# Will this change to a Trainium2 kernel pass its check?

The kernel runs 3 model parts in a row (loftr, wavlm, wan) on the 8 cores of one Trainium2 chip. It is written with Tile and Bass and kept as a source tree under src/, which a build step joins into one file. The check builds it, runs it in the instruction-level simulator with the race detector on, and compares the outputs with a reference. The source before the change passes.

## The change

~~~diff
--- a/src/common/stream.py
+++ b/src/common/stream.py
@@ -24,10 +24,10 @@
         lane.up(engine.dma_start(out=dst, in_=src), 16)
         lane.holds(holds, at=lane.n)
         return lane, lane.n
-    def halves(self, key, dst, w, parts=2):
+    def halves(self, key, dst, w, parts=2, only=None):
         src = weight_view(w)
         kt = src.shape[1]
-        for i in range(parts):
+        for i in range(parts) if only is None else [only]:
             rows = slice(i * kt // parts, (i + 1) * kt // parts)
             self.at[(*key, i)] = self.load(dst[:, rows, :], src[:, rows, :], dst)
 def weight_view(w):
--- a/src/loftr/front.py
+++ b/src/loftr/front.py
@@ -26,9 +26,9 @@
     s.small.up(nc.scalar.dma_start(out=t["l_bv"][0:1, :], in_=ins["loftr_b_v"].unsqueeze(0)), 16)
     s.small.holds(t["l_bias"], t["l_bv"], t["l_vrows"])
     s.rows.holds(t["l_vrows"])
-def later_loads(s, t, ins, names):
+def later_loads(s, t, ins, names, only=None):
     for name in names:
-        s.halves(("l", name), t["l_w" + name.lstrip("m")], ins["loftr_w_" + name])
+        s.halves(("l", name), t["l_w" + name.lstrip("m")], ins["loftr_w_" + name], only=only)
 def tokens_in(h, s, k, t):
     nc, pe, dve = h.nc, h.pe, h.dve
     bank = h.bank[0]
--- a/src/schedule.py
+++ b/src/schedule.py
@@ -43,13 +43,15 @@
     x.scatter((l["l_got"][:, :], l["l_send"][:, :]), pattern=ROWS)
     with s.block(h, "stream_loftr_o", gate=l["l_got"]):
         loftr_front.later_loads(s, l, ins, ("o",))
+        loftr_front.later_loads(s, l, ins, ("mup",), only=0)
     loftr.queries(h, k, l)
     loftr.prefix(h, k, l)
     x.scatter((l["l_pab"][:, :], l["l_pre"][:, :]), pattern=ROWS)
     loftr.inside(h, k, l)
     wan.mem_columns(h, k, n)
     with s.block(h, "stream_wavlm", gate=l["l_pab"], small=[s.late, s.bias]):
-        loftr_front.later_loads(s, l, ins, ("mup", "mdown"))
+        loftr_front.later_loads(s, l, ins, ("mup",), only=1)
+        loftr_front.later_loads(s, l, ins, ("mdown",))
         wavlm_loads.bias_loads(s.bias, nc.sync, w, ins)
         wavlm_loads.loads(s, w, ins, ("k", "v", "q"))
         wavlm_loads.small_loads(h, s.late, nc.sync, k, w, ins)
@@ -58,12 +60,14 @@
     loftr.feed_forward(h, k, l)
     with s.block(h, "stream_wavlm_o"):
         wavlm_loads.loads(s, w, ins, ("o",))
+        wan_loads.slot_columns(h, s, n, ins)
     wavlm.project(h, s, k, w, l["l_y"], l["l_y"][:, :, 0:NA])
     window(x, w)
     loftr.rows_out(h, k, l)
     wan.keep_warm(h, k, 10)
+    wavlm.attention(h, k, w)
     wavlm.vector_table(h, k, w)
-    wavlm.attention(h, k, w, l["l_y"], l["l_y"][:, :, 0:NA])
+    wavlm.close_attention(h, k, w, l["l_y"], l["l_y"][:, :, 0:NA])
     with s.block(h, "stream_mod", gate=w["w_vn"], small=[s.late]):
         wan_loads.late_small(h, s.late, nc.sync, n, ins)
         wan_loads.mod_columns(s, n, ins, 0)
@@ -74,9 +78,8 @@
     wan.modulation(h, k, n)
     x.gather((n["n_modg"][:, :].rearrange("p (r c) -> p r c", r=8), n["n_msend"][:, :]), stream="mod")
     y0.send(x, l["l_ynat"], w["w_xg1"][:, :, :, :])
-    with s.block(h, "stream_slots", gate=w["w_xg1"]):
-        wan_loads.slot_columns(h, s, n, ins)
-        wan_loads.square(s, n, ins, "cq", range(0, 1))
+    with s.block(h, "stream_cq0", gate=w["w_xg1"]):
+        wan_loads.square(s, n, ins, "cq", range(0, 2))
     wavlm.feed_forward(h, k, w)
     x.scatter(*((flat(w[f"w_parts{c}"]), flat(w[f"w_part{c}"])) for c in range(2)))
     wan.rope_tables(h, k, n)
@@ -84,14 +87,14 @@
     wan.fold(h, n, range(0, 3))
     wan.keep_warm(h, k, 8)
     with s.block(h, "stream_cq2", gate=w["w_parts1"]):
-        wan_loads.square(s, n, ins, "cq", range(1, 2))
+        wan_loads.square(s, n, ins, "cq", range(2, 4))
     wavlm.finish(h, k, w)
     wan.input_norm(h, k, n, w)
     x.gather((flat(n["n_ng"]), flat3(n["n_wn"])))
     wan.fold(h, n, range(3, 6))
     wan.keep_warm(h, k, 12)
-    with s.block(h, "stream_cq3", gate=n["n_ng"]):
-        wan_loads.square(s, n, ins, "cq", range(2, 4))
+    with s.block(h, "stream_o", gate=n["n_ng"]):
+        wan_loads.square(s, n, ins, "o", range(0, 3))
     wan.queries_keys(h, k, n)
     x.gather((n["n_sg"][:, :], n["n_srow"][:, :]), pattern="R p f -> S (R p) f")
     x.after(n["n_sg"][:, :])
@@ -101,7 +104,8 @@
     wan.keep_warm(h, k, 6, bank=5)
     x.settle("quiet")
     with s.block(h, "stream_co", gate=n["n_sg"]):
-        wan_loads.square(s, n, ins, "o", range(0, 4))
+        wan_loads.square(s, n, ins, "o", range(3, 4))
+        wan_loads.square(s, n, ins, "co", range(0, 3))
     wan.self_attention(h, k, n)
     x.scatter((flat(n["n_recv"]), flat(n["n_send"])))
     wan.normal_keys(h, k, n)
@@ -110,7 +114,7 @@
     wan.zeros(h, n)
     wavlm.rows_out(h, k, w)
     with s.block(h, "stream_last", gate=n["n_recv"]):
-        wan_loads.square(s, n, ins, "co", range(0, 4))
+        wan_loads.square(s, n, ins, "co", range(3, 4))
     wan.token_stages(h, k, n, w)
     with s.block(h, "stream_ffn"):
         wan_loads.feed_forward(s, n, ins)
--- a/src/wan/plan.py
+++ b/src/wan/plan.py
@@ -16,7 +16,7 @@
     ("n_memT", [128, 12, 256], BF16, "W2", 27648),
     ("n_junk", [128, 1536], BF16, "AC", 33472),
     ("n_junk32", [128, 2, 3, 128], F32, "W2", 30720),
-    ("n_kvs2", [128, 2, 2, 192], BF16, "W1", 18432),
+    ("n_kvs2", [128, 2, 2, 192], BF16, "WM", 12288),
     ("n_kv2g", [128, 2, 2, 8, 192], BF16, "WM", 0),
     ("n_k2T", [128, 12, 256], BF16, "WM", 12288),
     ("n_modg", [128, 72], F32, "CK", 15456),
--- a/src/wavlm/close.py
+++ b/src/wavlm/close.py
@@ -15,8 +15,6 @@
     nc, pe, act, dve = h.nc, h.pe, h.act, h.dve
     bank = h.bank[2]
     matmul.bias_cols(nc, bank[:, 0:384], t["w_bias"][:, 3, :], k["pick64"], 6, N)
-    pe.wait(act, act.n)
-    pe.wait(dve, dve.n)
     done = pe.up(matmul.weight_cols(nc, bank, t["w_wo"], t["w_mixT"], range(KT), 6, N))
     dve.wait(pe, done)
     x1 = dve.up(nc.vector.tensor_tensor(t["w_x1"][:, :, :], bank[:, 0:384].rearrange("p (k n) -> p k n", n=N), x, ALU.add))
--- a/src/wavlm/layer.py
+++ b/src/wavlm/layer.py
@@ -21,16 +21,20 @@
         h.nc.gpsimd.memset(k["rows2"][:, :], 0.0)
         h.pool.up(h.nc.gpsimd.memset(t["w_qbd"][:, :, :, :], 0.0))
         h.pool.holds(t["w_qbd"], k["rows2"])
-def attention(h, k, t, src, view):
+def attention(h, k, t):
     with h.section("wavlm_attend"):
-        used = [*h.bank[0:5], *h.bank[6:8]]
         attend.window_attention(h, k, t)
+        h.pe.holds(*_names(t, "kg", "qbd", "pos", "p", "vn", "pT"), k["ident"], k["flip"], *h.bank[0:5])
+        h.act.holds(*_names(t, "p", "pT", "neg", "sum", "mixT"), *h.bank[0:5])
+        h.dve.holds(*_names(t, "p", "pT", "neg", "sum", "mixT"), *h.bank[0:5])
+def close_attention(h, k, t, src, view):
+    with h.section("wavlm_close"):
+        used = [h.bank[2], *h.bank[6:8]]
         close.project(h, k, t, view)
         h.table(GELU)
-        h.pe.holds(*_names(t, "kg", "qbd", "pos", "p", "vn", "pT", "mixT", "wo", "bias", "x1b", "sq"), *used)
-        h.pe.holds(*(k[n] for n in ("ident", "flip", "pick64", "ones")))
-        h.act.holds(*_names(t, "p", "pT", "neg", "sum", "mixT", "x1", "x1b", "c", "sq", "rs", "n"), k["vecs2"], *used)
-        h.dve.holds(*_names(t, "p", "pT", "neg", "sum", "mixT", "x1", "c", "rs", "n"), src, k["vecs2"], *used)
+        h.pe.holds(*_names(t, "mixT", "wo", "bias", "x1b", "sq"), k["pick64"], k["ones"], k["ident"], *used)
+        h.act.holds(*_names(t, "x1", "x1b", "c", "sq", "rs", "n"), k["vecs2"], *used)
+        h.dve.holds(*_names(t, "x1", "c", "rs", "n"), src, k["vecs2"], *used)
 def feed_forward(h, k, t):
     with h.section("wavlm_ffn"):
         bias = k["vecs2"][:, B_UP : B_UP + FF_TILES]
~~~

## Review

The change moves weight streams earlier, splits the WavLM attention from its closing projection, drops two waits of the PE and moves n_kvs2 from region W1 to WM at 12288. This read asks what the order of the whole schedule is in src/schedule.py before the change.

~~~text
$ cat -n src/schedule.py | sed -n '1,80p'
1	from src.common import consts
2	from src.common.arena import Arena, BF16
3	from src.common.exchange import ROWS, Exchange
4	from src.common.lanes import Hands, Lane
5	from src.common.root import Rows
6	from src.common.stream import Stream
7	from src.loftr import front as loftr_front
8	from src.loftr import layer as loftr
9	from src.loftr import plan as loftr_plan
10	from src.loftr.config import NA, NB
11	from src.wan import layer as wan
12	from src.wan import loads as wan_loads
13	from src.wan import plan as wan_plan
14	from src.wavlm import layer as wavlm
15	from src.wavlm import plan as wavlm_plan
16	from src.wavlm import qkv as wavlm_loads
17	from src.wavlm.exchange import window
18	def flat(t, pattern="p a b c -> p a (b c)"):
19	    return t[:, :, :, :].rearrange(pattern)
20	def flat3(t):
21	    return t[:, :, :].rearrange("p a b -> p (a b)")
22	def run(tc, ins, outs):
23	    nc = tc.nc
24	    arena = Arena(nc)
25	    h = Hands(tc)
26	    s = Stream(tc)
27	    x = Exchange(tc)
28	    s.small, s.rows, s.late, s.bias = (Lane(tc, None, n) for n in ("small", "rows", "late", "bias"))
29	    k = arena.plan(consts.ROWS)
30	    l, w, n = arena.plan(loftr_plan.ROWS), arena.plan(wavlm_plan.ROWS), arena.plan(wan_plan.ROWS)
31	    ins = {name: v[:] for name, v in ins.items()}
32	    ins["table"] = nc.inline_tensor(consts.table_data(), name="table_in")[:, :]
33	    ins["percore"] = nc.inline_tensor(consts.per_core_data().reshape(8 * 128, consts.PER_CORE), name="percore_in")[:, :]
34	    y0, y1 = Rows(nc, "y0_all", NA + NB, BF16), Rows(nc, "y1_all", NA, BF16)
35	    loftr.opening(h, s, k, l, ins)
36	    with s.block(h, "stream_loftr", small=[s.late, s.bias]):
37	        wan_loads.mem_rows(s, n, ins)
38	        wan_loads.cross_columns(s, n, ins)
39	        wan_loads.bias_rows(s.late, nc.sync, n, ins)
40	        for rows in (y0, y1):
41	            rows.clear(s.bias, nc.sync, k["zero"])
42	    wavlm.zeros(h, k, w)
43	    x.scatter((l["l_got"][:, :], l["l_send"][:, :]), pattern=ROWS)
44	    with s.block(h, "stream_loftr_o", gate=l["l_got"]):
45	        loftr_front.later_loads(s, l, ins, ("o",))
46	    loftr.queries(h, k, l)
47	    loftr.prefix(h, k, l)
48	    x.scatter((l["l_pab"][:, :], l["l_pre"][:, :]), pattern=ROWS)
49	    loftr.inside(h, k, l)
50	    wan.mem_columns(h, k, n)
51	    with s.block(h, "stream_wavlm", gate=l["l_pab"], small=[s.late, s.bias]):
52	        loftr_front.later_loads(s, l, ins, ("mup", "mdown"))
53	        wavlm_loads.bias_loads(s.bias, nc.sync, w, ins)
54	        wavlm_loads.loads(s, w, ins, ("k", "v", "q"))
55	        wavlm_loads.small_loads(h, s.late, nc.sync, k, w, ins)
56	        wan_loads.vector_rows(h, s.late, nc.sync, k["rows2"], ins)
57	    loftr.closing(h, k, l, n)
58	    loftr.feed_forward(h, k, l)
59	    with s.block(h, "stream_wavlm_o"):
60	        wavlm_loads.loads(s, w, ins, ("o",))
61	    wavlm.project(h, s, k, w, l["l_y"], l["l_y"][:, :, 0:NA])
62	    window(x, w)
63	    loftr.rows_out(h, k, l)
64	    wan.keep_warm(h, k, 10)
65	    wavlm.vector_table(h, k, w)
66	    wavlm.attention(h, k, w, l["l_y"], l["l_y"][:, :, 0:NA])
67	    with s.block(h, "stream_mod", gate=w["w_vn"], small=[s.late]):
68	        wan_loads.late_small(h, s.late, nc.sync, n, ins)
69	        wan_loads.mod_columns(s, n, ins, 0)
70	        wan_loads.mod_columns(s, n, ins, 1)
71	        wavlm_loads.ffn_loads(s, w, ins)
72	    x.gather(*((flat(w[f"w_xg{c}"]), flat3(w[f"w_nb{c}"])) for c in range(2)))
73	    wan.cond(h, k, n)
74	    wan.modulation(h, k, n)
75	    x.gather((n["n_modg"][:, :].rearrange("p (r c) -> p r c", r=8), n["n_msend"][:, :]), stream="mod")
76	    y0.send(x, l["l_ynat"], w["w_xg1"][:, :, :, :])
77	    with s.block(h, "stream_slots", gate=w["w_xg1"]):
78	        wan_loads.slot_columns(h, s, n, ins)
79	        wan_loads.square(s, n, ins, "cq", range(0, 1))
80	    wavlm.feed_forward(h, k, w)
~~~

Lines 43 to 80 of src/schedule.py showed the order up to the WavLM feed forward, with vector_table ahead of attention at lines 65 and 66. This read asks what order the rest of the schedule has, from line 80 on.

~~~text
$ cat -n src/schedule.py | sed -n '80,140p'
80	    wavlm.feed_forward(h, k, w)
81	    x.scatter(*((flat(w[f"w_parts{c}"]), flat(w[f"w_part{c}"])) for c in range(2)))
82	    wan.rope_tables(h, k, n)
83	    wan.spread(h, k, n)
84	    wan.fold(h, n, range(0, 3))
85	    wan.keep_warm(h, k, 8)
86	    with s.block(h, "stream_cq2", gate=w["w_parts1"]):
87	        wan_loads.square(s, n, ins, "cq", range(1, 2))
88	    wavlm.finish(h, k, w)
89	    wan.input_norm(h, k, n, w)
90	    x.gather((flat(n["n_ng"]), flat3(n["n_wn"])))
91	    wan.fold(h, n, range(3, 6))
92	    wan.keep_warm(h, k, 12)
93	    with s.block(h, "stream_cq3", gate=n["n_ng"]):
94	        wan_loads.square(s, n, ins, "cq", range(2, 4))
95	    wan.queries_keys(h, k, n)
96	    x.gather((n["n_sg"][:, :], n["n_srow"][:, :]), pattern="R p f -> S (R p) f")
97	    x.after(n["n_sg"][:, :])
98	    x.gather((n["n_kv2g"][:, :, :, :, :].rearrange("p t a r c -> p (t a) r c"), flat(n["n_kvs2"], "p t a c -> p (t a) c")),
99	             pattern="R p j c -> S p j R c", stream="quiet")
100	    wan.values_rope(h, k, n)
101	    wan.keep_warm(h, k, 6, bank=5)
102	    x.settle("quiet")
103	    with s.block(h, "stream_co", gate=n["n_sg"]):
104	        wan_loads.square(s, n, ins, "o", range(0, 4))
105	    wan.self_attention(h, k, n)
106	    x.scatter((flat(n["n_recv"]), flat(n["n_send"])))
107	    wan.normal_keys(h, k, n)
108	    wan.turn_keys(h, k, n)
109	    wan.keep_warm(h, k, 3)
110	    wan.zeros(h, n)
111	    wavlm.rows_out(h, k, w)
112	    with s.block(h, "stream_last", gate=n["n_recv"]):
113	        wan_loads.square(s, n, ins, "co", range(0, 4))
114	    wan.token_stages(h, k, n, w)
115	    with s.block(h, "stream_ffn"):
116	        wan_loads.feed_forward(s, n, ins)
117	    x.gather(*((flat(n[f"n_hg{c}"]), flat3(n[f"n_h3{c}"])) for c in range(4)))
118	    y1.send(x, w["w_ynat"], n["n_hg3"][:, :, :, :])
119	    gate = nc.sync.keepalive_nop([nc.sync.lower_ap(n["n_hg3"][:, :, :, :])])
120	    with tc.issue_after(gate.ins):
121	        y0.store(nc.sync, outs[0][0 : 8 * NA, :], 0, NA)
122	        y0.store(nc.sync, outs[0][8 * NA :, :], NA, NB)
123	        y1.store(nc.sync, outs[1][:, :])
124	    wan.keep_warm(h, k, 10)
125	    x.settle()
126	    wan.feed_forward(h, k, n)
127	    x.scatter(*((flat(n[f"n_parts{c}"]), flat(n[f"n_part{c}"])) for c in range(4)))
128	    wan.finish(h, k, n)
129	    yall = [n[f"n_yall{b}"] for b in range(2)]
130	    x.direct([y[:, :, :] for y in yall], lambda rank: [(y[:, rank, :], n[f"n_ynat{b}"][:, :]) for b, y in enumerate(yall)],
131	             lambda rank: [0], "root")
132	    x.finish()
133	    for b, y in enumerate(yall):
134	        dst = outs[2][:, b * 768 : b * 768 + 768].rearrange("(r p) f -> p r f", p=NA)
135	        (nc.sync, nc.scalar)[b].dma_start(out=dst, in_=y[:, :, :])
~~~

Lines 80 to 135 of src/schedule.py gave the rest of the order: n_kvs2 is gathered at line 98, and o, co and the feed-forward weights follow. This read asks at which region, offset and size each Wan tile lies in src/wan/plan.py.

~~~text
$ cat -n src/wan/plan.py | sed -n '1,80p'
1	from src.common.arena import BF16, F32
2	ROWS = [
3	    ("n_wmod", [128, 12, 1152], BF16, "W1", 36864),
4	    *((f"n_wo{q}", [128, 3, 1536], BF16, "W1", 9216 * q) for q in range(4)),
5	    *((f"n_wcq{q}", [128, 3, 1536], BF16, "W1", 36864 + 9216 * q) for q in range(4)),
6	    *((f"n_wco{q}", [128, 3, 1536], BF16, "W2", 9216 * q) for q in range(4)),
7	    ("n_wup", [128, 12, 560], BF16, "W1", 0),
8	    ("n_wdown", [112, 5, 1536], BF16, "W1", 13440),
9	    *((f"n_hg{c}", [128, 8, 3, 64], BF16, "W1", 36864 + 3072 * c) for c in range(4)),
10	    *((f"n_part{c}", [128, 8, 3, 64], BF16, "W1", 49152 + 3072 * c) for c in range(4)),
11	    *((f"n_parts{c}", [128, 8, 3, 64], BF16, "W1", 61440 + 3072 * c) for c in range(4)),
12	    ("n_raw", [128, 12, 3, 256], BF16, "W1", 0),
13	    ("n_wckv", [128, 12, 384], BF16, "WM", 18432),
14	    ("n_wf", [128, 6, 6, 128], BF16, "WF", 0),
15	    ("n_mem", [128, 2, 1536], BF16, "W2", 36864),
16	    ("n_memT", [128, 12, 256], BF16, "W2", 27648),
17	    ("n_junk", [128, 1536], BF16, "AC", 33472),
18	    ("n_junk32", [128, 2, 3, 128], F32, "W2", 30720),
19	    ("n_kvs2", [128, 2, 2, 192], BF16, "W1", 18432),
20	    ("n_kv2g", [128, 2, 2, 8, 192], BF16, "WM", 0),
21	    ("n_k2T", [128, 12, 256], BF16, "WM", 12288),
22	    ("n_modg", [128, 72], F32, "CK", 15456),
23	    ("n_mods", [128, 72], F32, "CK", 15744),
24	    ("n_sc", [128, 12], BF16, "CK", 16032),
25	    ("n_mod0", [128, 12], BF16, "CK", 16064),
26	    ("n_bslot", [128, 8], F32, "CK", 16096),
27	    ("n_btmp", [128, 6], F32, "CK", 16320),
28	    ("n_msend", [128, 9], F32, "CK", 16160),
29	    ("n_gg", [128, 12], F32, "CK", 16224),
30	    ("n_r2", [128, 2], F32, "CK", 16288),
31	    ("n_bias", [12, 4, 128], BF16, "CK", 7264),
32	    ("n_bckv", [1, 384], BF16, "CK", 5152),
33	    ("n_wn", [128, 6, 64], BF16, "AC", 29888),
34	    ("n_ng", [128, 8, 6, 64], BF16, "W2", 18432),
35	    ("n_csn", [128, 12, 64], BF16, "W1", 64512),
36	    ("n_dup", [128, 12, 128], BF16, "W2", 24576),
37	    ("n_cs", [128, 2, 768], BF16, "WM", 24576),
38	    ("n_kq", [128, 1792], BF16, "AC", 0),
39	    ("n_rot", [128, 1792], BF16, "AC", 3584),
40	    ("n_sqr", [128, 2, 512], BF16, "AC", 7168),
41	    ("n_t1", [128, 2, 512], BF16, "AC", 9216),
42	    ("n_t2", [128, 2, 512], BF16, "AC", 33472),
43	    ("n_rk", [128, 512], F32, "AC", 11264),
44	    ("n_p", [128, 3, 512], BF16, "AC", 13312),
45	    ("n_v", [128, 4, 256], BF16, "AC", 16384),
46	    ("n_pT", [128, 4, 768], BF16, "WM", 18432),
47	    ("n_srow", [1, 1024], BF16, "AC", 25280),
48	    ("n_sg", [8, 1024], BF16, "AC", 31424),
49	    ("n_neg", [128, 6], F32, "AC", 23296),
50	    ("n_tot", [128, 6], F32, "AC", 23328),
51	    ("n_rq", [128, 6], F32, "AC", 23360),
52	    ("n_send", [128, 8, 2, 64], BF16, "AC", 18432),
53	    ("n_recv", [128, 8, 2, 64], BF16, "AC", 20480),
54	    ("n_mixB", [128, 4, 64], BF16, "AC", 22784),
55	    ("n_x2", [128, 12, 64], F32, "W2", 36864),
56	    ("n_x2b", [128, 12, 64], BF16, "W2", 39936),
57	    ("n_x3", [128, 12, 64], F32, "W2", 41472),
58	    ("n_x3b", [128, 12, 64], BF16, "W2", 44544),
59	    ("n_q2p", [128, 6, 4, 64], BF16, "AC", 0),
60	    ("n_p2", [128, 6, 256], BF16, "AC", 3072),
61	    ("n_pT2", [128, 12, 128], BF16, "AC", 6144),
62	    ("n_cmix", [128, 12, 64], BF16, "AC", 9216),
63	    ("n_c", [128, 12, 64], F32, "AC", 10752),
64	    ("n_sq", [128, 12, 64], BF16, "AC", 13824),
65	    ("n_n", [128, 12, 64], BF16, "AC", 15360),
66	    *((f"n_h3{c}", [128, 3, 64], BF16, "AC", 16896 + 384 * c) for c in range(4)),
67	    ("n_rs", [128, 64], F32, "AC", 22528),
68	    ("n_hid", [112, 5, 512], BF16, "WM", 18432),
69	    ("n_y", [128, 12, 64], BF16, "AC", 0),
70	    ("n_ynat0", [64, 768], BF16, "AC", 3072),
71	    ("n_ynat1", [64, 768], BF16, "AC", 4608),
72	    ("n_yall0", [64, 8, 768], BF16, "WM", 0),
73	    ("n_yall1", [64, 8, 768], BF16, "AC", 6144),
74	]
~~~

src/wan/plan.py lines 4 to 38 showed n_kvs2 moving onto the first 1536 bytes of n_k2T, n_wcq3 on n_csn, n_wo0 and n_wo1 on n_raw, and n_wco2 on n_ng and n_dup. The plan sets fixed offsets. This read asks what the up, wait and holds methods of a lane do in src/common/lanes.py, which line 4 of src/schedule.py imports.

~~~text
$ cat -n src/common/lanes.py | sed -n '1,80p'
1	from contextlib import contextmanager
2	LN_EXP, GELU = "natural_log_exp_and_others", "gelu_apprx_tanh_and_others"
3	class Lane:
4	    def __init__(self, tc, engine, name):
5	        self.e, self.sem, self.n, self.held = engine, tc.alloc_semaphore(name), 0, []
6	    def up(self, ins, by=1):
7	        ins.then_inc(self.sem, by)
8	        self.n += by
9	        return self.n
10	    def then(self, ins):
11	        self.wait(self, self.up(ins))
12	        return self.n
13	    def wait(self, lane, count):
14	        if count:
15	            self.e.wait_ge(lane.sem, count)
16	    def holds(self, *tensors, at=None):
17	        self.held.append((at, [t[:] for t in tensors]))
18	class Hands:
19	    def __init__(self, tc):
20	        self.tc, self.nc = tc, tc.nc
21	        nc = tc.nc
22	        self.pe, self.act, self.dve, self.pool = (
23	            Lane(tc, e, n) for e, n in ((nc.tensor, "pe"), (nc.scalar, "act"), (nc.vector, "dve"), (nc.gpsimd, "pool"))
24	        )
25	        self.sp = Lane(tc, nc.sync, "sp")
26	        self.lanes = [self.pe, self.act, self.dve, self.pool, self.sp]
27	        self._me = {}
28	        self.bank = [nc.alloc_psum_tensor(f"bank{i}", [128, 512]) for i in range(8)]
29	    def me(self, engine):
30	        key = str(engine.engine)
31	        if key not in self._me:
32	            self._me[key] = engine.partition_id()
33	        return self._me[key]
34	    def table(self, name):
35	        self.nc.scalar.preload_act_table_set(name)
36	    @contextmanager
37	    def section(self, name, extra=()):
38	        done = {}
39	        lanes = [*self.lanes, *extra]
40	        for lane in lanes:
41	            lane.n, lane.held = 0, []
42	        with self.tc.tile_critical(name=name, done=done):
43	            yield
44	            for lane in lanes:
45	                assert lane.n or not lane.held, f"{name}: {lane.sem} holds tensors but never counts"
46	                if lane.n:
47	                    done[(lane.sem, lane.n)] = []
48	                for at, tensors in lane.held:
49	                    done.setdefault((lane.sem, at or lane.n), []).extend(tensors)
~~~

n_kvs2 is a source of the gather in line 98 of src/schedule.py. This read asks what gather, scatter, after and settle wait for and hold in src/common/exchange.py.

~~~text
$ cat -n src/common/exchange.py | sed -n '1,80p'
1	from contextlib import ExitStack
2	from src.common.direct import send_all
3	ALL = [list(range(8))]
4	RING = 8
5	GATHER, SCATTER, ROWS = "R p f -> S p R f", "R p S f -> S p R f", "R (S p) f -> S (R p) f"
6	class Exchange:
7	    def __init__(self, tc):
8	        self.tc, self.last, self.open, self.taken = tc, None, {}, 0
9	    def settle(self, stream=None):
10	        if stream in self.open:
11	            cc, slot, count, sources, _ = self.open.pop(stream)
12	            cc.wait_inc(slot, count, acquire_for_writing=sources, block_collective=True)
13	    def _take(self, slots, stream):
14	        self.settle(stream)
15	        self.taken += slots
16	        for other in [o for o, sends in self.open.items() if self.taken - sends[-1] > RING]:
17	            self.settle(other)
18	    def _sends(self, pairs, stream=None, **how):
19	        tc = self.tc
20	        with ExitStack() as stack:
21	            if self.last is not None:
22	                stack.enter_context(tc.issue_after(self.last))
23	            self._take(len(pairs) + 1, stream)
24	            outs = [dst for dst, _ in pairs]
25	            cc = stack.enter_context(tc.collective(replica_groups=ALL, shared_outs=outs, sems=len(pairs) + 1, stream=stream))
26	            *slots, sent = cc.sems
27	            incs = [
28	                cc.remote_dma_broadcast_einops(dst, src, remote_sem=got, local_sem=sent, **how)
29	                for got, (dst, src) in zip(slots, pairs)
30	            ]
31	            for got, inc, (dst, _) in zip(slots, incs, pairs):
32	                cc.wait_inc(got, inc, acquire=[dst])
33	            own = tc.nc.gpsimd.remote_dma_broadcast_local_sem_inc * len(pairs)
34	            self.open[stream] = (cc, sent, own, [src for _, src in pairs], self.taken - len(pairs) - 1)
35	            self.last = cc.last_trigger.ins
36	    def gather(self, *pairs, pattern=GATHER, stream=None):
37	        self._sends(pairs, stream=stream, repeat=pattern)
38	    def scatter(self, *pairs, pattern=SCATTER):
39	        self._sends(pairs, rearrange=pattern)
40	    def after(self, arrived):
41	        pool = self.tc.nc.gpsimd
42	        with self.tc.issue_after(self.last):
43	            gate = pool.keepalive_nop([pool.lower_ap(arrived)])
44	        self.last = gate.ins
45	    def direct(self, outs, parcels, targets, stream):
46	        tc = self.tc
47	        with ExitStack() as stack:
48	            if self.last is not None:
49	                stack.enter_context(tc.issue_after(self.last))
50	            self._take(len(outs) + 1, stream)
51	            cc = stack.enter_context(tc.collective(
52	                replica_groups=ALL, shared_outs=outs, sems=len(outs) + 1, stream=stream, alternate_barrier_sems=True))
53	            send_all(tc, cc, parcels, targets, outs)
54	    def finish(self):
55	        for stream in list(self.open):
56	            self.settle(stream)
~~~

The change deletes two waits of the PE on the ACT and DVE lanes in src/wavlm/close.py. This read asks which instructions write and read bank 2 and w_mixT in the closing projection there.

~~~text
$ cat -n src/wavlm/close.py | sed -n '1,60p'
1	from concourse import mybir
2	from src.common import ffn, matmul, norms
3	from src.common.warm import filler
4	from src.wavlm.config import B_A, B_M, EPS, G_A, G_M, KT, N
5	ALU = mybir.AluOpType
6	BF16 = mybir.dt.bfloat16
7	def _norm(h, k, t, x, xb, count, gain, bias, out):
8	    norms.center_and_scale(
9	        h, x=t[x][:, :, :], xb=t[xb], ready=lambda i: i or h.pe.wait(h.act, count), ones=k["ones"][:, :],
10	        banks=(h.bank[6], h.bank[7]), c=t["w_c"][:, :, :], sq=t["w_sq"][:, :, :], rs=t["w_rs"][:, :],
11	        out=t["w_c"][:, :, :], kt=KT, n=N, eps=EPS, fill=filler(h, k, h.bank[2]),
12	    )
13	    return norms.gain_and_bias(h, x=t["w_c"], out=t[out], gain=k["vecs2"][:, gain : gain + KT], bias=k["vecs2"][:, bias : bias + KT], kt=KT)
14	def project(h, k, t, x):
15	    nc, pe, act, dve = h.nc, h.pe, h.act, h.dve
16	    bank = h.bank[2]
17	    matmul.bias_cols(nc, bank[:, 0:384], t["w_bias"][:, 3, :], k["pick64"], 6, N)
18	    pe.wait(act, act.n)
19	    pe.wait(dve, dve.n)
20	    done = pe.up(matmul.weight_cols(nc, bank, t["w_wo"], t["w_mixT"], range(KT), 6, N))
21	    dve.wait(pe, done)
22	    x1 = dve.up(nc.vector.tensor_tensor(t["w_x1"][:, :, :], bank[:, 0:384].rearrange("p (k n) -> p k n", n=N), x, ALU.add))
23	    act.wait(dve, x1)
24	    x1b = act.up(nc.scalar.copy(t["w_x1b"][:, :, :], t["w_x1"][:, :, :]))
25	    have = _norm(h, k, t, "w_x1", "w_x1b", x1b, G_A, B_A, "w_n")
26	    act.wait(*have[0])
27	    act.wait(*have[1])
28	    for c in range(2):
29	        act.holds(t[f"w_nb{c}"], at=act.up(nc.scalar.copy(t[f"w_nb{c}"][:, :, :], t["w_n"][:, 3 * c : 3 * c + 3, :])))
30	def finish(h, k, t):
31	    nc, pe, act, dve = h.nc, h.pe, h.act, h.dve
32	    bank = h.bank[2]
33	    done = ffn.fold(h, k, parts=[t["w_parts0"], t["w_parts1"]], bias=t["w_bias"][:, 4, :], bank=bank)
34	    dve.wait(pe, done)
35	    x2 = dve.up(nc.vector.tensor_tensor(
36	        t["w_x2"][:, :, :], bank[:, 0:384].rearrange("p (k n) -> p k n", n=N), t["w_n"][:, :, :], ALU.add))
37	    act.wait(dve, x2)
38	    x2b = act.up(nc.scalar.copy(t["w_x2b"][:, :, :], t["w_x2"][:, :, :]))
39	    _norm(h, k, t, "w_x2", "w_x2b", x2b, G_M, B_M, "w_y")
40	def token_major(h, k, t):
41	    nc, pe, act = h.nc, h.pe, h.act
42	    view = h.bank[3][0:N, 0:384].bitcast(BF16)
43	    for i in range(KT):
44	        ins = nc.tensor.transpose(view[:, i * 128 : (i + 1) * 128], t["w_y"][:, i, :], k["ident"][:, :])
45	    act.wait(pe, pe.up(ins))
46	    act.up(nc.scalar.copy(t["w_ynat"][:, :], view))
~~~

The attention section of WavLM writes w_mixT according to the holds in the diff of src/wavlm/layer.py. This grep asks in which file attend.window_attention is defined and where mixT is named in src/.

~~~text
$ grep -rnE 'def window_attention|mixT|def vector_table|def project|def rows_out' src
src/wan/crosskv.py:21:def project(h, k, t, banks):
src/wan/qkv.py:6:def project(h, k, t):
src/wavlm/layer.py:8:def project(h, s, k, t, src, view):
src/wavlm/layer.py:14:def vector_table(h, k, t):
src/wavlm/layer.py:30:        h.pe.holds(*_names(t, "kg", "qbd", "pos", "p", "vn", "pT", "mixT", "wo", "bias", "x1b", "sq"), *used)
src/wavlm/layer.py:32:        h.act.holds(*_names(t, "p", "pT", "neg", "sum", "mixT", "x1", "x1b", "c", "sq", "rs", "n"), k["vecs2"], *used)
src/wavlm/layer.py:33:        h.dve.holds(*_names(t, "p", "pT", "neg", "sum", "mixT", "x1", "c", "rs", "n"), src, k["vecs2"], *used)
src/wavlm/layer.py:51:def rows_out(h, k, t):
src/wavlm/close.py:14:def project(h, k, t, x):
src/wavlm/close.py:20:    done = pe.up(matmul.weight_cols(nc, bank, t["w_wo"], t["w_mixT"], range(KT), 6, N))
src/wavlm/plan.py:11:    ("w_mixT", [128, 6, 64], BF16, "CK", 13152),
src/wavlm/attend.py:5:def window_attention(h, k, t):
src/wavlm/attend.py:31:            lane.up(copy(t["w_mixT"][rows, part * 3 : part * 3 + 3, :], src))
src/wavlm/qkv.py:30:def project(h, s, k, t, x):
src/loftr/layer.py:69:        h.pe.holds(*_names(t, "mix", "mixT", "x1b", "sq", "wo", "bias"), n["n_memT"], n["n_wckv"], n["n_bckv"], *h.bank[1:6])
src/loftr/layer.py:72:        h.act.holds(*_names(t, "mixT", "x1", "x1b", "c", "sq", "n", "h"), k["vecs"], *h.bank[1:6])
src/loftr/layer.py:82:def rows_out(h, k, t):
src/loftr/close.py:7:def project(h, k, t, mixed):
src/loftr/close.py:11:    done = pe.up(matmul.weight_cols(nc, h.bank[5], t["l_wo"], t["l_mixT"], range(KT), 6, N))
src/loftr/plan.py:33:    ("l_mixT", [128, 6, 80], BF16, "AC", 12352),
src/loftr/attend.py:57:    return act.up(nc.scalar.copy(t["l_mixT"][:, :, :], view.rearrange("p (k n) -> p k n", n=N)))
~~~

The grep for mixT showed window_attention at line 5 of src/wavlm/attend.py and a write of w_mixT at line 31 there. This read asks which engines and banks the attention uses and what the last counts of each lane cover.

~~~text
$ cat -n src/wavlm/attend.py | sed -n '1,60p'
1	from concourse import mybir
2	from src.common import attend
3	from src.wavlm.config import N
4	BF16 = mybir.dt.bfloat16
5	def window_attention(h, k, t):
6	    nc, pe, act, dve = h.nc, h.pe, h.act, h.dve
7	    def score(pair, out):
8	        nc.tensor.matmul(out, lhsT=k["flip"][:, :], rhs=t["w_pos"][:, pair, :], start=True, stop=False, skip_group_check=True)
9	        return nc.tensor.matmul(
10	            out, lhsT=t["w_qbd"][:, pair, :, :], rhs=t["w_kg"][:, :, pair, :], start=False, stop=True,
11	            skip_group_check=True,
12	        )
13	    done = attend.weights(
14	        h, k, score=score, banks=h.bank[0:3], p=t["w_p"], pT=t["w_pT"], neg=t["w_neg"], total=t["w_sum"], turn_banks=h.bank[3:5],
15	    )
16	    for part in range(2):
17	        bank = h.bank[part]
18	        pe.wait(*done[part])
19	        for i in range(3):
20	            pair = part * 3 + i
21	            for rt in range(2):
22	                ins = nc.tensor.matmul(
23	                    bank[:, i * 128 : (i + 1) * 128], lhsT=t["w_vn"][:, rt, pair * 128 : (pair + 1) * 128],
24	                    rhs=t["w_pT"][:, pair * 2 + rt, :], start=rt == 0, stop=rt == 1,
25	                )
26	        mixed = pe.up(ins)
27	        for half, (lane, copy) in enumerate(((act, nc.scalar.copy), (dve, nc.vector.tensor_copy))):
28	            rows = slice(half * 64, half * 64 + 64)
29	            lane.wait(pe, mixed)
30	            src = bank[rows, 0:384].rearrange("p (k n) -> p k n", n=128)[:, :, half * 64 : half * 64 + 64]
31	            lane.up(copy(t["w_mixT"][rows, part * 3 : part * 3 + 3, :], src))
~~~

src/common/lanes.py line 41 sets each count to zero at a section, and src/wavlm/attend.py line 31 writes w_mixT. Hazards named: the lost waits on ACT and DVE, n_kvs2 on n_k2T, n_wcq3 on n_csn, n_wo0 and n_wo1 on n_raw, n_wco2 on n_ng and n_dup. src/schedule.py calls the Wan stages rope_tables, spread, fold, input_norm, fold again, queries_keys, normal_keys and turn_keys in this order. This read asks which tiles each of these sections holds in src/wan/layer.py, and for which engine.

~~~text
$ cat -n src/wan/layer.py | sed -n '1,80p'
1	from src.common import ffn
2	from src.common.lanes import GELU
3	from src.common.warm import warm
4	from src.wan import close, crosskv, mod, qkv, rope, selfatt, tokens
5	from src.wan.config import B_UP, KA, KB, KT, QA, QB, UP_ROWS, UP_TILES
6	def _names(t, *ns):
7	    return [t["n_" + n] for n in ns]
8	def cond(h, k, t):
9	    with h.section("wan_cond"):
10	        mod.silu(h, k, t)
11	        h.act.holds(t["n_mods"], k["vecs2"])
12	        h.dve.holds(*_names(t, "sc", "mods"), k["vecs2"])
13	def modulation(h, k, t):
14	    with h.section("wan_mod"):
15	        mod.columns(h, k, t, h.bank[7])
16	        h.pe.holds(*_names(t, "wmod", "sc"), h.bank[7])
17	        h.dve.holds(t["n_msend"], k["vecs2"], h.bank[7])
18	def keep_warm(h, k, count, bank=7):
19	    with h.section("warm"):
20	        warm(h, k, h.bank[bank], count)
21	        h.pe.holds(k["ident"], h.bank[bank])
22	def mem_columns(h, k, t):
23	    with h.section("wan_mem"):
24	        crosskv.turn_mem(h, k, t, h.bank[0:3])
25	        h.pe.holds(*_names(t, "mem", "memT"), k["ident"], *h.bank[0:3])
26	        h.act.holds(t["n_memT"], h.bank[1])
27	        h.dve.holds(t["n_memT"], h.bank[0], h.bank[2])
28	def normal_keys(h, k, t):
29	    with h.section("wan_normal_keys"):
30	        crosskv.normal_keys(h, k, t)
31	        h.act.holds(*_names(t, "kv2g", "junk", "r2"))
32	        h.dve.holds(*_names(t, "kv2g", "gg", "r2"), k["vecs2"])
33	def turn_keys(h, k, t):
34	    with h.section("wan_turn_keys"):
35	        crosskv.turn_keys(h, k, t, h.bank[0:3])
36	        h.pe.holds(t["n_kv2g"], k["ident"], *h.bank[0:3])
37	        h.act.holds(*_names(t, "gg", "k2T"), h.bank[1])
38	        h.dve.holds(*_names(t, "gg", "k2T"), h.bank[0], h.bank[2])
39	def spread(h, k, t):
40	    with h.section("wan_spread"):
41	        mod.slot_bias(h, k, t, h.bank[5], mod.spread(h, t))
42	        h.pe.holds(*_names(t, "raw", "mod0"), h.bank[5])
43	        h.dve.holds(*_names(t, "mod0", "modg", "mods", "bslot", "btmp"), k["vecs2"], k["percore"], h.bank[5])
44	def fold(h, t, rows):
45	    with h.section("wan_fold"):
46	        mod.fold(h, t, rows)
47	        h.act.holds(*_names(t, "raw", "mods", "junk32"))
48	        h.dve.holds(*_names(t, "raw", "mods", "wf", "junk32"))
49	def rope_tables(h, k, t):
50	    with h.section("wan_tables"):
51	        rope.tables(h, k, t, h.bank[4:6])
52	        h.pe.holds(t["n_dup"], k["ident"], *h.bank[4:6])
53	        h.act.holds(t["n_cs"], h.bank[5])
54	        h.dve.holds(*_names(t, "csn", "dup", "cs"), h.bank[4])
55	def input_norm(h, k, t, w):
56	    with h.section("wan_input"):
57	        close.input_norm(h, k, t, w, lambda i: None)
58	        h.pe.holds(w["w_y"], w["w_sq"], k["ones"], *h.bank[6:8])
59	        h.act.holds(w["w_c"], w["w_sq"], w["w_rs"], h.bank[7])
60	        h.dve.holds(w["w_y"], w["w_c"], w["w_rs"], t["n_wn"], *h.bank[6:8])
61	def queries_keys(h, k, t):
62	    with h.section("wan_qk"):
63	        qkv.project(h, k, t)
64	        h.pe.holds(*_names(t, "ng", "wf", "sqr"), k["cols"], *h.bank[0:6])
65	        h.act.holds(*_names(t, "sqr", "bslot"), *h.bank[0:6])
66	        h.dve.holds(*_names(t, "kq", "bslot"), k["vecs2"], *h.bank[0:6])
67	def values_rope(h, k, t):
68	    with h.section("wan_rope"):
69	        done = []
70	        for i, slot in enumerate((KA, KB, QA, QB)):
71	            done.append(rope.rotate(
72	                h, k, t, at=qkv.AT[slot], n=qkv.WIDTH[slot], bank=h.bank[i], buffer=i % 2, free=done[i - 2] if i > 1 else 0,
73	                table=512 if slot == QB else 0))
74	        qkv.values(h, t)
75	        h.pe.holds(*_names(t, "ng", "wf", "kq"), k["swap"], *h.bank[0:4], *h.bank[6:8])
76	        h.act.holds(t["n_v"], *h.bank[6:8])
77	        h.dve.holds(*_names(t, "v", "kq", "cs", "t1", "t2", "rot"), *h.bank[0:4], *h.bank[6:8])
78	def self_attention(h, k, t):
79	    with h.section("wan_selfatt"):
80	        keys, rq = selfatt.scales(h, k, t)
~~~

src/wan/layer.py showed the holds of the stages: n_raw, n_ng, n_wf and n_dup are listed for their readers. src/common/lanes.py lines 42 to 49 pass a done map to tile_critical; what a section waits for, when its tiles are free and how ring semaphores are reused remain open. This grep asks where docs/ treats tile_critical, done and semaphores that one section leaves and another counts.

~~~text
$ grep -rnE 'tile_critical|done=|acquire_for_writing|keepalive_nop|issue_after' docs
(library or docs, not printed)
~~~

The grep in docs/ pointed to lines 118 to 177 of docs/trainium-docs/programming-models/02-tile.md for sections with a done map. This read asks what an engine waits for at the entry of a section, what a tile left out of the map may do, and how a semaphore is shared between sections.

~~~text
$ cat -n docs/trainium-docs/programming-models/02-tile.md | sed -n '116,178p'
(library or docs, not printed)
~~~

For a section with a done map, 02-tile.md showed that Tile lets an instruction in the body start only after preceding uses of its operand tensors, that at a section's edges it also orders aliases (put on shared bytes by alloc_sbuf_tensor_at under different names), that listed counts run on across sections while the context is open, and that the kernel is to list values at which the tiles are finished. This read asks which engines write n_kvs2 and n_k2T in src/wan/crosskv.py, and what their counts cover.

~~~text
$ cat -n src/wan/crosskv.py | sed -n '1,75p'
1	import math
2	from concourse import mybir
3	from src.common import norms
4	from src.wan.config import D, EPS, G_CK, G_CQ
5	ALU, ACT = mybir.AluOpType, mybir.ActivationFunctionType
6	BF16 = mybir.dt.bfloat16
7	def turn_mem(h, k, t, banks):
8	    nc, pe, act, dve = h.nc, h.pe, h.act, h.dve
9	    for b, bank in enumerate(banks):
10	        view = bank[:, :].bitcast(BF16)
11	        for i in range(4):
12	            for tt in range(2):
13	                at = i * 256 + tt * 128
14	                src = t["n_mem"][:, tt, (b * 4 + i) * 128 : (b * 4 + i) * 128 + 128]
15	                ins = nc.tensor.transpose(view[:, at : at + 128], src, k["ident"][:, :])
16	        turned = pe.up(ins)
17	        lane, copy = (act, nc.scalar.copy) if b % 2 else (dve, nc.vector.tensor_copy)
18	        lane.wait(pe, turned)
19	        have = lane.up(copy(t["n_memT"][:, b * 4 : b * 4 + 4, :], view.rearrange("p (k r) -> p k r", r=256)))
20	        pe.wait(lane, have)
21	def project(h, k, t, banks):
22	    nc, pe = h.nc, h.pe
23	    counts = []
24	    for tt, bank in enumerate(banks):
25	        out = bank[:, 0:384]
26	        nc.tensor.matmul(out, lhsT=k["ones"][0:1, :], rhs=t["n_bckv"][0:1, :], start=True, stop=False)
27	        for kk in range(12):
28	            ins = nc.tensor.matmul(out, lhsT=t["n_memT"][:, kk, tt * 128 : tt * 128 + 128], rhs=t["n_wckv"][:, kk, :], start=False, stop=kk == 11)
29	        counts.append(pe.up(ins))
30	    return counts
31	def store(h, t, banks, counts):
32	    nc, act, dve = h.nc, h.act, h.dve
33	    for tt, bank in enumerate(banks):
34	        lane, copy = (act, nc.scalar.copy) if tt else (dve, nc.vector.tensor_copy)
35	        lane.wait(h.pe, counts[tt])
36	        lane.holds(t["n_kvs2"], at=lane.up(copy(t["n_kvs2"][:, tt, :, :], bank[:, 0:384].rearrange("p (a c) -> p a c", a=2))))
37	def _rows(t, tt):
38	    return t["n_kv2g"][:, tt, 0, :, :].rearrange("p r c -> p (r c)")
39	def normal_keys(h, k, t):
40	    nc, act, dve = h.nc, h.act, h.dve
41	    vecs = k["vecs2"]
42	    nc.vector.tensor_tensor(t["n_gg"][:, :], vecs[:, G_CQ : G_CQ + 12], vecs[:, G_CK : G_CK + 12], ALU.mult)
43	    for tt in range(2):
44	        act.then(nc.scalar.activation(t["n_junk"][:, :], _rows(t, tt), ACT.Square, accum_out=t["n_r2"][:, tt : tt + 1]))
45	    dve.wait(act, norms.rsqrt(h, t["n_r2"][:, :], t["n_r2"][:, :], 1.0 / D, EPS))
46	    for tt in range(2):
47	        ins = nc.vector.tensor_scalar(_rows(t, tt), _rows(t, tt), t["n_r2"][:, tt : tt + 1], None, ALU.mult)
48	    dve.up(ins)
49	def turn_keys(h, k, t, banks):
50	    nc, pe, act, dve = h.nc, h.pe, h.act, h.dve
51	    for b, bank in enumerate(banks):
52	        view = bank[:, :].bitcast(BF16)
53	        for i in range(4):
54	            head = b * 4 + i
55	            for tt in range(2):
56	                src = _rows(t, tt)[:, head * 128 : head * 128 + 128]
57	                ins = nc.tensor.transpose(view[:, i * 256 + tt * 128 : i * 256 + tt * 128 + 128], src, k["ident"][:, :])
58	        turned = pe.up(ins)
59	        lane = act if b % 2 else dve
60	        lane.wait(pe, turned)
61	        for i in range(4):
62	            head = b * 4 + i
63	            out, src, g = t["n_k2T"][:, head, :], view[:, i * 256 : i * 256 + 256], t["n_gg"][:, head : head + 1]
64	            if lane is act:
65	                ins = nc.scalar.activation(out, src, ACT.Copy, scale=g)
66	            else:
67	                ins = nc.vector.tensor_scalar(out, src, g, None, ALU.mult)
68	        lane.up(ins)
~~~

src/wan/crosskv.py lines 36 and 68 count the last accesses of store and turn_keys. Line 102 of src/schedule.py settles the quiet gather before n_k2T is written, with n_kvs2 in acquire_for_writing of src/common/exchange.py line 12, and 02-tile.md line 154 extends edge ordering to aliases that alloc_sbuf_tensor_at put on shared bytes under different names. The warm.py filler was not opened. The question left is whether the check of the changed kernel agrees with the forecast.

## Verdict

1. The change streams half of l_wup, n_raw and parts of wcq, wo and wco earlier, splits WavLM attention from its closing projection, drops two PE waits and moves n_kvs2 to WM 12288.
2. PE waits: close.py lines 18 and 19 ordered the read of w_mixT at line 20; the bias matmul at line 17 writes bank 2 ahead of them. The new section edge orders that read, since the attention lists mixT and banks 0 to 4 for ACT and DVE at their last counts (attend.py line 31), and with a done map Tile adds the waits of an instruction in the body for preceding uses of its operand tensors.
3. n_kvs2 occupies WM 12288 to 13824, beside n_kv2g (ends at 12288) and on n_k2T. turn_keys writes n_k2T after x.settle("quiet"), which names n_kvs2 in acquire_for_writing. This weighs most and comes out ordered.
4. wo0 and wo1 follow n_raw, held by spread and fold. wcq0 to wcq2 follow n_wmod, held by wan_mod; wcq3 follows n_csn, held by wan_tables. wco2 follows n_ng and n_dup, held by PE in wan_rope and wan_tables.
5. l_wup halves lie in two sections, each listed; listed ring counts continue across sections while the context is open (02-tile.md line 157).
6. Queues: these SP loads of the squares wait for work traced earlier, so no cycle was found. The filler code stays unread, a small open risk.

Forecast: passes.

## The check

~~~text
tile_stack_loftr_wavlm_wan.py: 40 modules, 2027 lines
Relative error of output 0 in the simulator: 3.018e-03
Relative error of output 1 in the simulator: 8.437e-03
Relative error of output 2 in the simulator: 8.072e-03
1 passed
~~~

## What the pass rests on

The check printed that the changed kernel passes, with relative errors of 3.018e-03, 8.437e-03 and 8.072e-03. The safety of streaming wo2 ahead of the quiet gather rests on the place of n_kvs2. This grep asks which file holds the check that reports a read of bytes last written through another tensor, and whether it names DMAs.

~~~text
$ grep -rnE 'potentially conflicting|uninitialized' lib/concourse
(library or docs, not printed)
~~~

The grep pointed to check_uninitialized_reads at lines 453 and 1131 of lib/concourse/bass_interp_rust.pyi and line 176 of lib/concourse/timeline_sim.py, and did not show whether a remote DMA's source is checked. This patch moves n_kvs2 back to W1 18432 and leaves all else as it passed. How does the check fail when wo2 is streamed onto the unsent n_kvs2?

The place of n_kvs2 at WM 12288 keeps its bytes intact from crosskv.store in loftr_close until the quiet gather sends them. Back at W1 18432 it shares bytes with n_wo2, which block stream_o now loads before that gather. At the edges of a section Tile orders aliases that alloc_sbuf_tensor_at put on shared bytes under different names like overlapping accesses to one tensor (02-tile.md line 154), so the load of n_wo2 likely waits for the copies into n_kvs2 and the gather then for the load. No race arises, but the gather sends weights in place of the cross keys and values: a read of bytes last written through n_wo2, or wrong values in output 2 if the source is not checked.

~~~diff
--- a/src/wan/plan.py
+++ b/src/wan/plan.py
@@ -16,7 +16,7 @@
     ("n_memT", [128, 12, 256], BF16, "W2", 27648),
     ("n_junk", [128, 1536], BF16, "AC", 33472),
     ("n_junk32", [128, 2, 3, 128], F32, "W2", 30720),
-    ("n_kvs2", [128, 2, 2, 192], BF16, "WM", 12288),
+    ("n_kvs2", [128, 2, 2, 192], BF16, "W1", 18432),
     ("n_kv2g", [128, 2, 2, 8, 192], BF16, "WM", 0),
     ("n_k2T", [128, 12, 256], BF16, "WM", 12288),
     ("n_modg", [128, 72], F32, "CK", 15456),
~~~

Bad read: the build passes, then the simulator likely stops at the quiet gather, whose source n_kvs2 holds bytes last written through n_wo2. The message likely says potentially conflicting and names both tensors.

~~~text
tile_stack_loftr_wavlm_wan.py: 40 modules, 2027 lines
E   concourse.bass_interp.WorkerFailure: Worker process crashed during simulation: 1 (exit code 1), 2 (exit code 1), 3 (exit code 1), 4 (exit code 1), 5 (exit code 1), 6 (exit code 1), 7 (exit code 1)
E   Worker 1 raised RuntimeError: Attempt to read data for sbuf tensor timed_kernel/n_kvs2_218 (id: 131) accessed memory that's potentially conflicting with
E     - timed_kernel/n_wo2_187 (debug: Some(OpDebugInfo(OpDebugInfoData { op_name: None, tensorizer_id: None, filename: Some("tile_stack_loftr_wavlm_wan.py"), lineno: Some(25), bass_funcname: Some("common_arena__Arena.place"), kernel_name: Some("test_tile_stack_loftr_wavlm_wan:timed_kernel"), 
E    [len(self.mem_ids) = 188]
E   caused by RuntimeError: in instruction I-3693: OpDebugInfo(OpDebugInfoData { op_name: None, tensorizer_id: None, filename: Some("tile_stack_loftr_wavlm_wan.py"), lineno: Some(87), bass_funcname: Some("common_exchange__Exchange._sends"), kernel_name: Some("test_tile_stack_loftr_wavlm_wan:timed_kernel"), 
E   (The other workers' errors are in this exception's `raised`, and on stderr.)
1 failed
~~~

## Why

In the changed src/schedule.py, block stream_o loads n_wo2 (W1 18432 in src/wan/plan.py) ahead of the quiet gather that sends n_kvs2. The change moves n_kvs2 to WM 12288, off those bytes, and the check passed. With n_kvs2 alone put back at W1 18432, worker 1 stopped in an instruction of Exchange._sends: a read of n_kvs2 met bytes potentially conflicting with n_wo2. The runs do not isolate the two PE waits dropped in src/wavlm/close.py, the split attention or the other earlier streams.

Here n_kvs2 held where the tiles that later reuse its bytes (n_wo2 and n_wdown before the change, n_k2T after) were written in traced order behind the quiet gather and its settle, and failed where n_wo2 shared its bytes and was loaded ahead of that gather.

Read before the verdict: src/schedule.py:1-80, src/schedule.py:80-140, src/wan/plan.py:1-80, src/common/lanes.py:1-80, src/common/exchange.py:1-80, src/wavlm/close.py:1-60, src/wavlm/attend.py:1-60, src/wan/layer.py:1-80, docs/trainium-docs/programming-models/02-tile.md:116-178, src/wan/crosskv.py:1-75.
